# Will this change to a Trainium2 kernel pass its check?

The kernel runs 3 model parts in a row (amd135, samvit, qwen05) on the 8 cores of one Trainium2 chip. It is written with Tile and Bass and kept as a source tree under src/, which a build step joins into one file. The check builds it, runs it in the instruction-level simulator with the race detector on, and compares the outputs with a reference. The source before the change passes.

## The change

~~~diff
--- a/src/amd135/feed.py
+++ b/src/amd135/feed.py
@@ -33,7 +33,7 @@
     nc, s, sb = k.nc, k.s, k.sb
     outproj.mix_operand(k, nc.scalar.copy, nc.scalar.wait_ge, 0)
     outproj.mix_operand(k, nc.scalar.copy, nc.scalar.wait_ge, 1)
-    nc.scalar.wait_ge(s.summed, 2)
+    nc.scalar.wait_ge(s.widened, 2)
     norm.square(k, sb.x[:], sb.hid[:].rearrange("p a f -> p (a f)")[:, 0:768], st)
     nc.scalar.wait_ge(s.scaled, 1)
     for n in range(PIECES):
@@ -43,17 +43,16 @@
     mlp.hid_out(k, PIECES - 1)
 def dve(k, st, gain, last):
     nc, s, sb = k.nc, k.s, k.sb
-    for i in range(2):
-        nc.vector.wait_ge(s.joined, i + 1)
-        outproj.residual(k, i, i, s.summed, sb.xn)
+    outproj.add_residual(k, sb.xn, (0, 1), s.joined, 1, s.summed)
     for i in range(2):
         norm.gain_blocks(k, sb.hT2, gain, i, 2 + i)
+    outproj.add_residual(k, sb.x, (0, 1), s.joined, 1, s.widened)
     nc.vector.wait_ge(s.scaled, 1)
     for n in range(PIECES):
         mlp.gate_times_up(k, n, st[:, 4:5])
-    for i, bank in enumerate(DOWN):
-        nc.vector.wait_ge(s.down_done, 2 * (PIECES - 1) + i + 1)
-        outproj.residual(k, bank, i, s.summed_f, sb.xb, not last)
+    outproj.add_residual(k, sb.xb, DOWN, s.down_done, 2 * PIECES - 1, s.next_in)
+    if not last:
+        outproj.add_residual(k, sb.x, DOWN, s.down_done, 2 * PIECES - 1, s.next_x)
 def run(k, layer, w, loads, last):
     s, sb, bank = k.s, k.sb, k.whole
     st, gain = sb.stats_m, sb.gains[:, GAIN_M[layer] : GAIN_M[layer] + 6]
@@ -61,7 +60,7 @@
         (s.mix_flipped, 2): [sb.mixF[:], sb.mixH[:]],
         (s.mix_ready, 2): [],
         (s.joined, 2): [sb.mixT[:], w["o"][:]],
-        (s.summed, 2): [], (s.cleared, 1): [sb.kq[:]],
+        (s.summed, 2): [], (s.widened, 2): [], (s.cleared, 1): [sb.kq[:]],
         (s.squared, 1): [], (s.scaled, 1): [sb.minus_half[:]], (s.pool_step, 3): [],
         (s.flipped, 2): [sb.xn[:]],
         (s.operand, 2): [sb.gains[:]],
@@ -72,8 +71,10 @@
         (s.hid_flipped, PIECES): [sb.hid[:], sb.tables[:]],
         (s.hid_ready, PIECES): [bank[4], bank[5]],
         (s.down_done, 2 * PIECES): [w[6 + 3 * n][:] for n in range(PIECES)] + [sb.hidT[:]],
-        (s.summed_f, 2): [sb.x[:], sb.xb[:], bank[6], bank[7]],
+        (s.next_in, 2): [sb.x[:], sb.xb[:], bank[6], bank[7]],
     }
+    if not last:
+        done[(s.next_x, 2)] = [sb.x[:], bank[6], bank[7]]
     with k.tc.tile_critical(name=f"amd{layer}_feed", done=done):
         pe(k, w, loads)
         act(k, st)
--- a/src/common/outproj.py
+++ b/src/common/outproj.py
@@ -33,13 +33,10 @@
                 p, at = row
                 last = nc.tensor.matmul(out, lhsT=sb.ones[p : p + 1, :], rhs=sb.rows[p : p + 1, at + c.start : at + c.stop], start=False, stop=True)
             last.then_inc(s.joined, 1)
-def residual(k, bank, i, signal, narrow=None, wide=True):
+def add_residual(k, out, banks, ready, first, signal):
     nc, x = k.nc, k.sb.x
-    c = slice(384 * i, 384 * i + 384)
-    ps = k.banks[bank][:, 0:384]
-    if narrow is not None:
-        last = nc.vector.tensor_tensor(narrow[:, c], ps, x[:, c], OP.add)
-    if wide:
-        last = nc.vector.tensor_tensor(x[:, c], ps, x[:, c], OP.add)
-    last.then_inc(signal, 1)
+    for i, bank in enumerate(banks):
+        c = slice(384 * i, 384 * i + 384)
+        nc.vector.wait_ge(ready, first + i)
+        nc.vector.tensor_tensor(out[:, c], k.banks[bank][:, 0:384], x[:, c], OP.add).then_inc(signal, 1)
 
--- a/src/common/signals.py
+++ b/src/common/signals.py
@@ -3,7 +3,7 @@
     "squared scaled pool_step flipped operand "
     "projected evacuated turn_step turned split heads_out values_out "
     "scored maxed rowed row_copied spread raised mixed inverted normed cleared "
-    "mix_flipped mix_ready joined summed summed_f gate_done up_done bent bent_twice hid_done hid_flipped hid_ready down_done "
+    "mix_flipped mix_ready joined summed widened next_in next_x gate_done up_done bent bent_twice hid_done hid_flipped hid_ready down_done "
     "down_step centered aggregated"
 ).split()
 RING = 16
--- a/src/samvit/feed.py
+++ b/src/samvit/feed.py
@@ -41,10 +41,8 @@
         nc.scalar.activation(sb.hid[:, n % 2, :], k.banks[EXPAND[n % 2][0]], ACT.Gelu_apprx_tanh).then_inc(s.hid_done, 1)
 def dve(k, st, gain, bias):
     nc, s, sb = k.nc, k.s, k.sb
-    for i in range(2):
-        nc.vector.wait_ge(s.joined, i + 1)
-        outproj.residual(k, i, i, s.summed)
-    nc.vector.wait_ge(s.summed, 2)
+    outproj.add_residual(k, sb.x, (0, 1), s.joined, 1, s.widened)
+    nc.vector.wait_ge(s.widened, 2)
     norm.moments(k, sb.x, st)
     norm.center(k, sb.x, sb.xn, st)
     for i in range(2):
@@ -53,9 +51,7 @@
         nc.vector.wait_ge(s.hid_flipped, n + 1)
         ps = k.banks[FLIP[n % 2]][:, 0:256].bitcast(BF)
         nc.vector.tensor_copy(sb.hidT[:, n % 3].rearrange("p b t -> p (b t)"), ps).then_inc(s.hid_ready, 1)
-    for i, bank in enumerate(DOWN):
-        nc.vector.wait_ge(s.down_done, 2 * (PIECES - 1) + i + 1)
-        outproj.residual(k, bank, i, s.summed_f, sb.xb, False)
+    outproj.add_residual(k, sb.xb, DOWN, s.down_done, 2 * PIECES - 1, s.next_in)
 def run(k, w, loads):
     s, sb, bank = k.s, k.sb, k.whole
     st = sb.stats_m
@@ -64,7 +60,7 @@
         (s.mix_flipped, 2): [sb.mixF[:], sb.mixH[:]],
         (s.mix_ready, 2): [],
         (s.joined, 2): [sb.mixT[:], w["o"][:]],
-        (s.summed, 2): [],
+        (s.widened, 2): [],
         (s.aggregated, 2): [], (s.squared, 1): [], (s.scaled, 1): [sb.minus_half[:]], (s.pool_step, 1): [],
         (s.centered, 2): [st[:]],
         (s.flipped, 2): [sb.xn[:]],
@@ -74,7 +70,7 @@
         (s.hid_flipped, PIECES): [sb.hid[:], sb.tables[:]],
         (s.hid_ready, PIECES): [bank[4], bank[5]],
         (s.down_done, 2 * PIECES): [w[5 + 2 * n][:] for n in range(PIECES)] + [sb.hidT[:], sb.rows[:], sb.ones[:]],
-        (s.summed_f, 2): [sb.x[:], sb.xb[:], bank[6], bank[7]],
+        (s.next_in, 2): [sb.x[:], sb.xb[:], bank[6], bank[7]],
     }
     with k.tc.tile_critical(name="sam_feed", done=done):
         stream.refill(k, loads, done)
~~~

## Review

The diff rewrites the vector-engine residual adds in src/amd135/feed.py, splitting them over s.summed, s.widened, s.next_in and s.next_x. This look at lines 1 to 80 of that file, the first hunk's file, asks which engines wait on s.summed and what the tensor, scalar and vector engines run in order.

~~~text
$ cat -n src/amd135/feed.py | sed -n '1,80p'
1	from src.common import attention, mlp, norm, outproj, stream
2	from src.common.mlp import DOWN, EXPAND
3	from src.amd135.config import EPS, GAIN_M, PIECES, WIDTH
4	def pe(k, w, loads):
5	    s, sb = k.s, k.sb
6	    outproj.flip_full(k)
7	    outproj.join(k, w["o"], (0, 1, 2, 3))
8	    outproj.flip_half(k)
9	    outproj.join(k, w["o"], (4, 5), None)
10	    for i in range(2):
11	        k.nc.tensor.wait_ge(s.summed, i + 1)
12	        norm.flip_blocks(k, sb.xn, i, 2 + i)
13	    def both(n):
14	        for i, signal in enumerate((s.gate_done, s.up_done)):
15	            stream.arrived(k, w, 4 + 3 * n + i, loads)
16	            mlp.expand(k, n, w[4 + 3 * n + i], EXPAND[n % 2][i], signal, n == 0 and i == 0)
17	    def down(n):
18	        stream.arrived(k, w, 6 + 3 * n, loads)
19	        mlp.contract(k, n, w[6 + 3 * n], n == PIECES - 1)
20	    both(0)
21	    both(1)
22	    mlp.flip_hid(k, 0)
23	    both(2)
24	    down(0)
25	    mlp.flip_hid(k, 1)
26	    both(3)
27	    mlp.flip_hid(k, 2)
28	    down(1)
29	    down(2)
30	    mlp.flip_hid(k, 3)
31	    down(3)
32	def act(k, st):
33	    nc, s, sb = k.nc, k.s, k.sb
34	    outproj.mix_operand(k, nc.scalar.copy, nc.scalar.wait_ge, 0)
35	    outproj.mix_operand(k, nc.scalar.copy, nc.scalar.wait_ge, 1)
36	    nc.scalar.wait_ge(s.summed, 2)
37	    norm.square(k, sb.x[:], sb.hid[:].rearrange("p a f -> p (a f)")[:, 0:768], st)
38	    nc.scalar.wait_ge(s.scaled, 1)
39	    for n in range(PIECES):
40	        mlp.bend_gate(k, n, st[:, 3:4])
41	        if n:
42	            mlp.hid_out(k, n - 1)
43	    mlp.hid_out(k, PIECES - 1)
44	def dve(k, st, gain, last):
45	    nc, s, sb = k.nc, k.s, k.sb
46	    for i in range(2):
47	        nc.vector.wait_ge(s.joined, i + 1)
48	        outproj.residual(k, i, i, s.summed, sb.xn)
49	    for i in range(2):
50	        norm.gain_blocks(k, sb.hT2, gain, i, 2 + i)
51	    nc.vector.wait_ge(s.scaled, 1)
52	    for n in range(PIECES):
53	        mlp.gate_times_up(k, n, st[:, 4:5])
54	    for i, bank in enumerate(DOWN):
55	        nc.vector.wait_ge(s.down_done, 2 * (PIECES - 1) + i + 1)
56	        outproj.residual(k, bank, i, s.summed_f, sb.xb, not last)
57	def run(k, layer, w, loads, last):
58	    s, sb, bank = k.s, k.sb, k.whole
59	    st, gain = sb.stats_m, sb.gains[:, GAIN_M[layer] : GAIN_M[layer] + 6]
60	    done = {
61	        (s.mix_flipped, 2): [sb.mixF[:], sb.mixH[:]],
62	        (s.mix_ready, 2): [],
63	        (s.joined, 2): [sb.mixT[:], w["o"][:]],
64	        (s.summed, 2): [], (s.cleared, 1): [sb.kq[:]],
65	        (s.squared, 1): [], (s.scaled, 1): [sb.minus_half[:]], (s.pool_step, 3): [],
66	        (s.flipped, 2): [sb.xn[:]],
67	        (s.operand, 2): [sb.gains[:]],
68	        (s.gate_done, PIECES): [w[4 + 3 * n][:] for n in range(PIECES)],
69	        (s.up_done, PIECES): [w[5 + 3 * n][:] for n in range(PIECES)] + [sb.hT2[:]],
70	        (s.bent, PIECES): [], (s.bent_twice, PIECES): [],
71	        (s.hid_done, PIECES): [sb.gated[:], st[:], bank[0], bank[2]],
72	        (s.hid_flipped, PIECES): [sb.hid[:], sb.tables[:]],
73	        (s.hid_ready, PIECES): [bank[4], bank[5]],
74	        (s.down_done, 2 * PIECES): [w[6 + 3 * n][:] for n in range(PIECES)] + [sb.hidT[:]],
75	        (s.summed_f, 2): [sb.x[:], sb.xb[:], bank[6], bank[7]],
76	    }
77	    with k.tc.tile_critical(name=f"amd{layer}_feed", done=done):
78	        pe(k, w, loads)
79	        act(k, st)
80	        norm.scale(k, st, WIDTH, EPS, True)
~~~

On the tensor engine s.summed is awaited at lines 10-11, on the scalar engine at line 36; lines 16 and 19 then start mlp.expand into EXPAND and mlp.contract. The new second add reads banks 0 and 1 after norm.gain_blocks, so this look at mlp, called and imported there, asks which banks EXPAND and DOWN name and what mlp.expand awaits.

~~~text
$ cat -n src/common/mlp.py | sed -n '1,70p'
1	from src.common.kinds import ACT, BF, OP
2	EXPAND, FLIP, DOWN = ((0, 1), (2, 3)), (4, 5), (6, 7)
3	def expand(k, n, w, bank, signal, first_waits, row=None):
4	    nc, sb, s = k.nc, k.sb, k.s
5	    if n >= 2:
6	        nc.tensor.wait_ge(s.hid_done, n - 1)
7	    for b in range(6):
8	        if first_waits and b in (0, 3):
9	            nc.tensor.wait_ge(s.operand, 1 + b // 3)
10	        last = nc.tensor.matmul(k.banks[bank], lhsT=sb.hT2[:, b, :], rhs=w[:, b, :], start=b == 0, stop=b == 5 and row is None)
11	    if row is not None:
12	        p, c = row
13	        last = nc.tensor.matmul(k.banks[bank], lhsT=sb.ones[p : p + 1, :], rhs=sb.rows[p : p + 1, c : c + 512], start=False, stop=True)
14	    last.then_inc(signal, 1)
15	def flip_hid(k, n):
16	    nc, sb, s = k.nc, k.sb, k.s
17	    nc.tensor.wait_ge(s.hid_done, n + 1)
18	    if n >= 2:
19	        nc.tensor.wait_ge(s.hid_ready, n - 1)
20	    ps = k.banks[FLIP[n % 2]][:, 0:256].bitcast(BF)
21	    for b in range(4):
22	        last = nc.tensor.transpose(ps[:, b * 128 : b * 128 + 128], sb.hid[:, n % 2, b * 128 : b * 128 + 128], sb.ident)
23	    last.then_inc(s.hid_flipped, 1)
24	def contract(k, n, w, last_piece, row=None):
25	    nc, sb, s = k.nc, k.sb, k.s
26	    nc.tensor.wait_ge(s.hid_ready, n + 1)
27	    for i, bank in enumerate(DOWN):
28	        c = slice(i * 384, i * 384 + 384)
29	        for b in range(4):
30	            last = nc.tensor.matmul(
31	                k.banks[bank][:, 0:384], lhsT=sb.hidT[:, n % 3, b, :], rhs=w[:, b, c],
32	                start=n == 0 and b == 0, stop=last_piece and b == 3 and row is None,
33	            )
34	        if last_piece and row is not None:
35	            p, at = row
36	            last = nc.tensor.matmul(k.banks[bank][:, 0:384], lhsT=sb.ones[p : p + 1, :], rhs=sb.rows[p : p + 1, at + c.start : at + c.stop], start=False, stop=True)
37	        last.then_inc(s.down_done, 1)
38	def bend_gate(k, n, half_scale):
39	    nc, sb, s = k.nc, k.sb, k.s
40	    nc.scalar.wait_ge(s.gate_done, n + 1)
41	    if n >= 2:
42	        nc.scalar.wait_ge(s.hid_done, n - 1)
43	    nc.scalar.activation(sb.gated[:, n % 2, :], k.banks[EXPAND[n % 2][0]], ACT.Tanh, scale=half_scale).then_inc(s.bent, 1)
44	def hid_out(k, n):
45	    nc, sb, s = k.nc, k.sb, k.s
46	    nc.scalar.wait_ge(s.hid_flipped, n + 1)
47	    ps = k.banks[FLIP[n % 2]][:, 0:256].bitcast(BF)
48	    nc.scalar.copy(sb.hidT[:, n % 3].rearrange("p b t -> p (b t)"), ps).then_inc(s.hid_ready, 1)
49	def gate_times_up(k, n, half_square):
50	    nc, sb, s = k.nc, k.sb, k.s
51	    g, u = (k.banks[b] for b in EXPAND[n % 2])
52	    t = sb.gated[:, n % 2, :]
53	    nc.vector.wait_ge(s.bent, n + 1)
54	    nc.vector.scalar_tensor_tensor(t, t, 1.0, g, OP.add, OP.mult).then_inc(s.bent_twice, 1)
55	    nc.vector.wait_ge(s.bent_twice, n + 1)
56	    nc.vector.wait_ge(s.up_done, n + 1)
57	    if n >= 2:
58	        nc.vector.wait_ge(s.hid_flipped, n - 1)
59	    nc.vector.scalar_tensor_tensor(sb.hid[:, n % 2, :], t, half_square, u, OP.mult, OP.mult).then_inc(s.hid_done, 1)
~~~

EXPAND is (0,1),(2,3) and DOWN (6,7) at mlp.py line 2; the first piece writes bank 0 and waits for s.operand 1, then 2, at lines 8-9. Hazard one: banks 0 and 1 overwritten under the late add. Hazards two and three: sb.x ordering, and semaphore counts. norm.gain_blocks, from feed.py line 50, comes next: does it raise s.operand, and on which engine?

~~~text
$ cat -n src/common/norm.py | sed -n '1,60p'
1	from src.common.kinds import ACT, BF, OP
2	def square(k, x, junk, st):
3	    k.nc.scalar.activation(junk, x, ACT.Square, accum_out=st[:, 0:1]).then_inc(k.s.squared, 1)
4	def scale(k, st, width, eps, halves):
5	    nc, s, n = k.nc, k.s, st.shape[0]
6	    nc.gpsimd.wait_ge(s.squared, 1)
7	    nc.gpsimd.tensor_scalar(st[:, 1:2], st[:, 0:1], 1.0 / width, eps, OP.mult, OP.add).then_inc(s.pool_step, 1)
8	    nc.gpsimd.wait_ge(s.pool_step, 1)
9	    last = nc.gpsimd.tensor_tensor(st[:, 2:3], st[:, 1:2], k.sb.minus_half[0:n], OP.pow)
10	    if halves:
11	        last.then_inc(s.pool_step, 1)
12	        nc.gpsimd.wait_ge(s.pool_step, 2)
13	        nc.gpsimd.tensor_scalar(st[:, 3:4], st[:, 2:3], 0.5, None, OP.mult).then_inc(s.pool_step, 1)
14	        nc.gpsimd.wait_ge(s.pool_step, 3)
15	        last = nc.gpsimd.tensor_tensor(st[:, 4:5], st[:, 3:4], st[:, 2:3], OP.mult)
16	    last.then_inc(s.scaled, 1)
17	def flip_blocks(k, x, i, bank):
18	    ps = k.banks[bank].bitcast(BF)
19	    for b in range(3):
20	        c = (3 * i + b) * 128
21	        last = k.nc.tensor.transpose(ps[:, b * 128 : b * 128 + 128], x[:, c : c + 128], k.sb.ident)
22	    last.then_inc(k.s.flipped, 1)
23	def gain_blocks(k, hT, gain, i, bank):
24	    nc, s = k.nc, k.s
25	    nc.vector.wait_ge(s.flipped, i + 1)
26	    ps = k.banks[bank][:, 0:192].bitcast(BF).rearrange("p (b t) -> p b t", b=3)
27	    g = gain[:, 3 * i : 3 * i + 3].unsqueeze(2).to_broadcast([128, 3, 128])
28	    nc.vector.tensor_tensor(hT[:, 3 * i : 3 * i + 3, :], ps, g, OP.mult).then_inc(s.operand, 1)
29	def moments(k, x, st):
30	    nc, s = k.nc, k.s
31	    for i in range(2):
32	        nc.vector.bn_stats(st[:, 6 * i : 6 * i + 6], x[:, 384 * i : 384 * i + 384]).then_inc(s.aggregated, 1)
33	    nc.vector.wait_ge(s.aggregated, 2)
34	    nc.vector.bn_aggr(st[:, 12:14], st[:, 0:12]).then_inc(s.squared, 1)
35	def deviation_scale(k, st, eps):
36	    nc, s = k.nc, k.s
37	    nc.gpsimd.wait_ge(s.squared, 1)
38	    nc.gpsimd.tensor_scalar(st[:, 14:15], st[:, 13:14], eps, None, OP.add).then_inc(s.pool_step, 1)
39	    nc.gpsimd.wait_ge(s.pool_step, 1)
40	    nc.gpsimd.tensor_tensor(st[:, 15:16], st[:, 14:15], k.sb.minus_half[:], OP.pow).then_inc(s.scaled, 1)
41	def center(k, x, xn, st):
42	    nc, s = k.nc, k.s
43	    nc.vector.wait_ge(s.scaled, 1)
44	    for i in range(2):
45	        c = slice(384 * i, 384 * i + 384)
46	        nc.vector.tensor_scalar(xn[:, c], x[:, c], st[:, 12:13], st[:, 15:16], OP.subtract, OP.mult).then_inc(s.centered, 1)
47	def gain_bias_blocks(k, hT, gain, bias, i, bank):
48	    nc, s = k.nc, k.s
49	    nc.vector.wait_ge(s.flipped, i + 1)
50	    ps = k.banks[bank][:, 0:192].bitcast(BF)
51	    for b in range(3):
52	        n = 3 * i + b
53	        last = nc.vector.tensor_scalar(hT[:, n, :], ps[:, b * 128 : b * 128 + 128], gain[:, n : n + 1], bias[:, n : n + 1], OP.mult, OP.add)
54	    last.then_inc(s.operand, 1)
~~~

The tensor engine's first piece depends on s.operand, per mlp.py lines 8-9. Beyond the norm source, the complete list of users of the touched semaphores matters: which lines in src raise or await s.operand, s.summed, s.summed_f and s.joined, and does any file outside the diff still use outproj.residual or s.summed?

~~~text
$ grep -rnE 's\.operand|s\.summed|s\.joined|s\.scaled|outproj\.residual|next_in|next_x|widened' src
src/samvit/feed.py:45:        nc.vector.wait_ge(s.joined, i + 1)
src/samvit/feed.py:46:        outproj.residual(k, i, i, s.summed)
src/samvit/feed.py:47:    nc.vector.wait_ge(s.summed, 2)
src/samvit/feed.py:58:        outproj.residual(k, bank, i, s.summed_f, sb.xb, False)
src/samvit/feed.py:66:        (s.joined, 2): [sb.mixT[:], w["o"][:]],
src/samvit/feed.py:67:        (s.summed, 2): [],
src/samvit/feed.py:68:        (s.aggregated, 2): [], (s.squared, 1): [], (s.scaled, 1): [sb.minus_half[:]], (s.pool_step, 1): [],
src/samvit/feed.py:71:        (s.operand, 2): [sb.gains[:]],
src/samvit/feed.py:77:        (s.summed_f, 2): [sb.x[:], sb.xb[:], bank[6], bank[7]],
src/samvit/heads.py:10:    done[(s.operand, 2)] += [sb.gains[:], sb.minus_half[:], st[:]]
src/samvit/heads.py:12:    done |= {(s.aggregated, 2): [], (s.squared, 1): [], (s.scaled, 1): [], (s.pool_step, 1): [], (s.centered, 2): [sb.xb[:]], (s.flipped, 2): []}
src/schedule.py:68:        return [(w[first], s.joined, 2)] + now(w, *rest)
src/common/norm.py:16:    last.then_inc(s.scaled, 1)
src/common/norm.py:28:    nc.vector.tensor_tensor(hT[:, 3 * i : 3 * i + 3, :], ps, g, OP.mult).then_inc(s.operand, 1)
src/common/norm.py:40:    nc.gpsimd.tensor_tensor(st[:, 15:16], st[:, 14:15], k.sb.minus_half[:], OP.pow).then_inc(s.scaled, 1)
src/common/norm.py:43:    nc.vector.wait_ge(s.scaled, 1)
src/common/norm.py:54:    last.then_inc(s.operand, 1)
src/common/mlp.py:9:            nc.tensor.wait_ge(s.operand, 1 + b // 3)
src/common/outproj.py:35:            last.then_inc(s.joined, 1)
src/common/attention.py:121:    k.nc.gpsimd.wait_ge(k.s.scaled, 1)
src/common/qkv.py:9:            nc.tensor.wait_ge(s.operand, 1 + b // 3)
src/common/qkv.py:56:        nc.scalar.wait_ge(s.scaled, 1)
src/common/qkv.py:97:        (s.operand, 2): [],
src/amd135/feed.py:11:        k.nc.tensor.wait_ge(s.summed, i + 1)
src/amd135/feed.py:36:    nc.scalar.wait_ge(s.summed, 2)
src/amd135/feed.py:38:    nc.scalar.wait_ge(s.scaled, 1)
src/amd135/feed.py:47:        nc.vector.wait_ge(s.joined, i + 1)
src/amd135/feed.py:48:        outproj.residual(k, i, i, s.summed, sb.xn)
src/amd135/feed.py:51:    nc.vector.wait_ge(s.scaled, 1)
src/amd135/feed.py:56:        outproj.residual(k, bank, i, s.summed_f, sb.xb, not last)
src/amd135/feed.py:63:        (s.joined, 2): [sb.mixT[:], w["o"][:]],
src/amd135/feed.py:64:        (s.summed, 2): [], (s.cleared, 1): [sb.kq[:]],
src/amd135/feed.py:65:        (s.squared, 1): [], (s.scaled, 1): [sb.minus_half[:]], (s.pool_step, 3): [],
src/amd135/feed.py:67:        (s.operand, 2): [sb.gains[:]],
src/amd135/feed.py:75:        (s.summed_f, 2): [sb.x[:], sb.xb[:], bank[6], bank[7]],
src/amd135/heads.py:9:    done[(s.operand, 2)] += [sb.gains[:], sb.minus_half[:]]
src/amd135/heads.py:10:    done |= {(s.squared, 1): [], (s.scaled, 1): [], (s.pool_step, 1): [], (s.flipped, 2): []}
~~~

norm.py line 28 raises s.operand per gain block on the vector engine, and feed.py line 50 runs both blocks before the moved add, so mlp.py line 9 can let bank 0 be written earlier. The list leaves outproj.residual callers in the two feed files. stream.arrived, from feed.py line 15, precedes that write: does it wait for anything of the moved add?

~~~text
$ cat -n src/common/stream.py | sed -n '1,60p'
1	from src.common.arena import ring_piece
2	UNITS = (0, 3, 6, 9) + tuple(range(12, 36, 2))
3	class Piece:
4	    def __init__(self, k, name, place, shape, loads, unit=None):
5	        self.tensor = ring_piece(k.nc, k.arena, name, UNITS[place] if unit is None else unit, shape)
6	        self.place = place
7	        self.loads = [(cut(self.tensor), src) for cut, src in loads]
8	    def __getitem__(self, index):
9	        return self.tensor[index]
10	def rows_of(src):
11	    return src.rearrange("(b p) n -> p b n", p=128)
12	def whole(t):
13	    return t[:]
14	def head_rows(src):
15	    heads = src.rearrange("(j t e) n -> e j t n", j=4, t=3)
16	    return [
17	        (lambda t: t[0:64, 0:4, :], heads[:, :, 0, :]), (lambda t: t[64:128, 0:4, :], heads[:, :, 2, :]),
18	        (lambda t: t[0:64, 4:6, :], heads[:, 0:4:2, 1, :]), (lambda t: t[64:128, 4:6, :], heads[:, 1:4:2, 1, :]),
19	    ]
20	def start(k, name, loads):
21	    done = {}
22	    with k.tc.tile_critical(name=name, done=done):
23	        refill(k, loads, done)
24	def arrived(k, w, place, loads):
25	    if any(piece is w[place] for piece, _, _ in loads):
26	        k.nc.tensor.wait_ge(k.s.ring[w[place].place], 16 * len(w[place].loads))
27	def refill(k, loads, done):
28	    for piece, signal, count in loads:
29	        if signal is not None:
30	            k.nc.sync.wait_ge(signal, count)
31	        sem = k.s.ring[piece.place]
32	        for out, src in piece.loads:
33	            k.nc.sync.dma_start(out=out, in_=src).then_inc(sem, 16)
34	        done[(sem, 16 * len(piece.loads))] = [piece[:]]
~~~

Line 68 of src/schedule.py names s.joined 2 as the release of a weight slot, printed by the semaphore search. The open point is whether a weight load that stream.arrived waits for could be tied to the moved add. Which events does the schedule attach to the loads of the amd135 feed weights?

~~~text
$ cat -n src/schedule.py | sed -n '40,110p'
40	    qwen_load.small_tables(k)
41	def store(k, out):
42	    k.nc.sync.dma_start(out=out[:, :].rearrange("(r p) f -> p r f", r=8), in_=k.sb.gather[:])
43	def transformer(k, heads, attend, feed, shared=(), beside=None, between=None):
44	    with exchange.open_attention(k, shared) as cc:
45	        heads()
46	        exchange.send_heads(k, cc)
47	        if beside:
48	            beside(cc)
49	        attend()
50	        exchange.send_full_mix(k, cc)
51	        exchange.send_half_mix(k, cc)
52	    if between:
53	        between()
54	    feed()
55	def run(tc, ins, outs):
56	    nc = tc.nc
57	    arena = open_arena(nc)
58	    k = SimpleNamespace(tc=tc, nc=nc, ins=ins, outs=outs, arena=arena, sb=arena.sb, banks=arena.banks, whole=arena.whole, s=open_signals(tc))
59	    a0, a1, w = amd_loads.pieces(k, 0), amd_loads.pieces(k, 1), sam_loads.pieces(k)
60	    s = k.s
61	    def now(w, *places):
62	        return [(w[p], None, 0) for p in places]
63	    def heard(w, *places):
64	        first, *rest = places
65	        return [(w[first], s.scored, 1)] + now(w, *rest)
66	    def joined(w, *places):
67	        first, *rest = places
68	        return [(w[first], s.joined, 2)] + now(w, *rest)
69	    with tc.manual_schedule(engines=IN_ORDER):
70	        k.pid = nc.gpsimd.partition_id()
71	        k.odd = k.pid % 2
72	        prologue(k)
73	        stream.start(k, "stream", now(a0, *"kqvo"))
74	        transformer(
75	            k, lambda: amd_heads.run(k, 0, a0, []),
76	            lambda: amd_attend.run(k, 0, heard(a0, *range(4, 12))),
77	            lambda: amd_feed.run(k, 0, a0, joined(a0, 12, 13, 14, 15) + now(a1, *"kqvo"), False),
78	            beside=lambda cc: later_tables(k), between=lambda: consts.gains_to_columns(k, k.sb.gains_late, 38, 24, 5),
79	        )
80	        transformer(
81	            k, lambda: amd_heads.run(k, 1, a1, []),
82	            lambda: amd_attend.run(k, 1, heard(a1, *range(4, 12))),
83	            lambda: amd_feed.run(k, 1, a1, joined(a1, 12, 13, 14, 15) + now(w, *"kqvo"), True),
84	        )
85	        transformer(
86	            k, lambda: sam_heads.run(k, w, []),
87	            lambda: sam_attend.run(k, heard(w, 4, 5, 6, 7, 8, 9)),
88	            lambda: sam_feed.run(k, w, joined(w, *range(10, 16))),
89	            shared=[k.sb.gather], beside=lambda cc: exchange.gather_rows(k, cc, exchange.SLOTS, k.sb.xb[:]), between=lambda: store(k, outs[0]),
90	        )
91	    q = open_plan(k)
92	    qwen_load.weights(k, q)
93	    qwen.cache_transposes(k, q)
94	    qwen.share_input(k, q)
95	    with exchange.open_exchange(k, [k.sb.gather], 1) as cc:
96	        exchange.gather_rows(k, cc, 0, k.sb.xb[:])
97	    store(k, outs[1])
98	    qwen.qkv(k, q)
99	    qwen.own_tokens(k, q)
100	    qwen.attention(k, q)
101	    qwen.out_project(k, q)
102	    qwen.share_h(k, q)
103	    qwen.feed_forward(k, q)
104	    qwen.collect(k, q)
~~~

The diff adds three names and drops summed_f in src/common/signals.py, so the count of semaphores grows, which is the hazard of shared or exhausted semaphores. How are the names turned into semaphores, and does a limit stand there?

~~~text
$ cat -n src/common/signals.py | sed -n '1,60p'
1	from types import SimpleNamespace
2	NAMES = (
3	    "squared scaled pool_step flipped operand "
4	    "projected evacuated turn_step turned split heads_out values_out "
5	    "scored maxed rowed row_copied spread raised mixed inverted normed cleared "
6	    "mix_flipped mix_ready joined summed summed_f gate_done up_done bent bent_twice hid_done hid_flipped hid_ready down_done "
7	    "down_step centered aggregated"
8	).split()
9	RING = 16
10	def open_signals(tc):
11	    s = SimpleNamespace(**{n: tc.alloc_semaphore(n) for n in NAMES})
12	    s.ring = [tc.alloc_semaphore(f"ring{i}") for i in range(RING)]
13	    return s
~~~

stream.arrived waits where the piece is in the loads given, and schedule.py lines 77 and 83 give amd135 feed places 12 to 15 and the next layer's pieces, so places 4 and 5 bring no wait. signals.py shows a plain allocation. Where are banks placed, and do banks 0 and 1 stand alone?

~~~text
$ grep -rnE 'banks|whole|open_arena|psum|PSUM' src/common/arena.py
60:def open_arena(nc):
75:    twos = [nc.alloc_psum_tensor(f"banks{i}{i + 1}", [128, 1024], F32) for i in (0, 2)]
76:    ones = [nc.alloc_psum_tensor(f"bank{i}", [128, 512], F32) for i in range(4, 8)]
77:    banks = [t[:, c : c + 512] for t in twos for c in (0, 512)] + [t[:] for t in ones]
78:    whole = [t[:] for t in twos for _ in range(2)] + [t[:] for t in ones]
79:    return SimpleNamespace(base=base, total=total, start=start, sb=put, banks=banks, whole=whole)
~~~

The diff puts sb.x, bank 6 and bank 7 under both s.next_in and s.next_x in one done dictionary, a refusal hazard. tile_critical is called with it at feed.py line 77. Where in the library is tile_critical defined, and where does it handle done?

~~~text
$ grep -rnE 'tile_critical|done\b.*(items|dict)|_critical_done' lib/concourse
(library or docs, not printed)
~~~

arena.py lines 75 and 77 give banks 0 and 1 the two halves of one PSUM tensor, so bank 0 of the first expansion is the bank the moved add reads. The library search pointed to tile_rust.pyi line 849 for tile_critical and its done. What does done require of its entries, and does it refuse a tile listed twice?

~~~text
$ cat -n lib/concourse/tile_rust.pyi | sed -n '849,925p'
(library or docs, not printed)
~~~

Still open on the tensor engine's side is what mlp.expand overwrites. Which banks does outproj.join write, and where is s.joined raised?

~~~text
$ cat -n src/common/outproj.py | sed -n '1,50p'
1	from src.common.kinds import BF, OP
2	def flip_full(k):
3	    nc, sb, s = k.nc, k.sb, k.s
4	    ps = k.banks[2][:, 0:256].bitcast(BF)
5	    flat = sb.mixF[:].rearrange("p r f -> p (r f)")
6	    for b in range(4):
7	        last = nc.tensor.transpose(ps[:, b * 128 : b * 128 + 128], flat[:, b * 128 : b * 128 + 128], sb.ident)
8	    last.then_inc(s.mix_flipped, 1)
9	def flip_half(k):
10	    nc, sb, s = k.nc, k.sb, k.s
11	    ps = k.banks[3][:, 0:128].bitcast(BF)
12	    for r in range(8):
13	        j, p = r // 2, r % 2
14	        rows, c = slice(64 * (j % 2), 64 * (j % 2) + 64), 128 * (j // 2) + 64 * p
15	        last = nc.tensor.transpose(ps[rows, c : c + 64], sb.mixH[:, r, :], sb.ident[0:64, 0:64])
16	    last.then_inc(s.mix_flipped, 1)
17	def mix_operand(k, copy, wait, part):
18	    sb, s = k.sb, k.s
19	    wait(s.mix_flipped, part + 1)
20	    lo, hi = ((0, 4), (4, 6))[part]
21	    ps = k.banks[2 + part][:, 0 : 64 * (hi - lo)].bitcast(BF)
22	    copy(sb.mixT[:, lo:hi, :].rearrange("p b t -> p (b t)"), ps).then_inc(s.mix_ready, 1)
23	def join(k, w, blocks, row=None):
24	    nc, sb, s = k.nc, k.sb, k.s
25	    nc.tensor.wait_ge(s.mix_ready, 1 if blocks[0] == 0 else 2)
26	    for n in range(2):
27	        c = slice(n * 384, n * 384 + 384)
28	        out = k.banks[n][:, 0:384]
29	        for b in blocks:
30	            last = nc.tensor.matmul(out, lhsT=sb.mixT[:, b, :], rhs=w[:, b, c], start=b == 0, stop=b == 5 and row is None)
31	        if blocks[-1] == 5:
32	            if row is not None:
33	                p, at = row
34	                last = nc.tensor.matmul(out, lhsT=sb.ones[p : p + 1, :], rhs=sb.rows[p : p + 1, at + c.start : at + c.stop], start=False, stop=True)
35	            last.then_inc(s.joined, 1)
36	def residual(k, bank, i, signal, narrow=None, wide=True):
37	    nc, x = k.nc, k.sb.x
38	    c = slice(384 * i, 384 * i + 384)
39	    ps = k.banks[bank][:, 0:384]
40	    if narrow is not None:
41	        last = nc.vector.tensor_tensor(narrow[:, c], ps, x[:, c], OP.add)
42	    if wide:
43	        last = nc.vector.tensor_tensor(x[:, c], ps, x[:, c], OP.add)
44	    last.then_inc(signal, 1)
~~~

outproj.py line 28 shows outproj.join fills columns 0 to 383 of banks 0 and 1, and line 35 raises s.joined. The stub shows a done signature without rules on repeated tiles. Do the docs, by their lines on done, refuse a tile listed under two semaphores, as s.next_in and s.next_x list sb.x?

~~~text
$ grep -rnE 'done=|`done`|done entr|entry of done|in done' docs
(library or docs, not printed)
~~~

The docs page 02-tile.md line 147 answered that a tile under several keys counts as finished when all are reached, so the double listing of sb.x is allowed; line 118 says that Tile puts no wait of its own between two instructions of the section body. The open question for the check: does the detector report the tensor engine's bank 0 write against the moved vector add?

## Verdict

1. In src/amd135/feed.py the change leaves the xn add before norm.gain_blocks and moves the x add, which also reads banks 0 and 1 (arena.py 75-77, outproj.py 39), behind both gain blocks.
2. Before, outproj.residual made both adds and then raised s.summed (outproj.py 41-44). feed.py 10-11 made the tensor engine wait for count 1 before the first flip and count 2 before the second, so the reads of bank 0 ended before the first flip, those of bank 1 before the second, and both before the expansion.
3. Now s.summed follows the xn add alone. mlp.expand of piece 0 writes bank 0 (mlp.py 2, 10) after s.operand 1 (line 9), raised by the first gain block (norm.py 28), ahead of the x add on the vector engine. Bank 1 is written after s.operand 2, also ahead of it. s.widened is awaited in the diff by the scalar engine.
4. No other wait helps: places 4 and 5 are absent from the feed's loads (schedule.py 77, 83; stream.py 25), and hid_done is awaited from piece 2 (mlp.py 5). Tile puts no wait of its own between two instructions of the body (02-tile.md 118).
5. sb.x: square waits for s.widened 2, closed by the diff. A cycle: flips need s.summed, which precedes the gain blocks; closed. Double listing is allowed (02-tile.md 147). The grep shows no residual caller outside the two feeds. A limit on semaphores stays open, weighed low.
6. Banks 0 and 1 are overwritten while the x add may read them: data race.

Forecast: data race.

## The check

~~~text
tile_stack_amd135_samvit_qwen05.py: 27 modules, 1358 lines
E   concourse.bass_interp.WorkerRaceCondition: Worker process crashed during simulation: 1 (exit code 1), 2 (exit code 1), 3 (exit code 1), 4 (exit code 1), 5 (exit code 1), 7 (exit code 1), 8 (exit code 1)
E   Worker 1 raised bass_rust.PsumBankConflict: PSUM bank conflict (core 0): DVE READ(banks01) and the earlier PE WRITE(banks01) both use PSUM bank 0, partitions 0-31, and nothing orders them: the earlier instruction is PE instruction #244 and engine DVE is only synchronized with PE instructions through #240. Two engines may not access one 2048-byte PSUM bank within the same 32-partition quadrant at the same time, reads included and whether or not their bytes overlap (here partitions 0-127 on PE and 0-127 on DVE): the bank is one single-ported RAM per partition and the hardware does not arbitrate. On trn2 the NEFF runs to completion and NRT reports TRAINIUM_NC_ERROR_TYPE_PSUM_COLLISION (NRT_EXEC_COMPLETED_WITH_ERR, code 1004), a colliding read can return corrupted data and a colliding Activation or DVE write is mostly dropped; measured for every pairing of a PE write, an Activation read or write and a DVE read or write in one block, clean across quadrants and across banks. Order the two with a semaphore wait, or put them on different banks. (neuron-cc's scheduler fences such pairs, i
E   Prior Instruction I-790 :  PE Matmult wait:S[operand]>=4 out=[dt.float32@banks01_set:[[1024, 128], [1, 512]]] in=[dt.bfloat16@timed_kernel/amd0_gate0_145_set+1536:[[3072, 128], [1, 512]], dt.bfloat16@timed_kernel/hT2_113_set+384:[[768, 128], [1, 128]]] start_tensor_calc=False stop_tensor_calc=False tile_size=(128, 128) tile_position=(0, 0)  layer=timed_kernel
E   Current Instruction I-945 : DVE TensorTensor wait:S[joined]>=1 out=[dt.float32@timed_kernel/x_94_set:[[768, 128], [1, 384]]] in=[dt.float32@banks01_set:[[1024, 128], [1, 384]], dt.float32@timed_kernel/x_94_set:[[768, 128], [1, 384]]] op=AluOpType.add  update:S[widened]++1 layer=timed_kernel
E   Prior WRITE AP: PhysicalAccessPattern(ap=[[1024, 128], [1, 512]], offset=0, dtype=dt.float32, dynamic_ap_info=None, memref='banks01', memsetref='banks01_set', shape_register=None, bass_ap=None)
E   Current READ AP: PhysicalAccessPattern(ap=[[1024, 128], [1, 384]], offset=0, dtype=dt.float32, dynamic_ap_info=None, memref='banks01', memsetref='banks01_set', shape_register=None, bass_ap=None)
E   Prior Instruction Traceback:
E     File "test_sim_stack_amd135_samvit_qwen05.py", line 1161, in test_tile_stack_amd135_samvit_qwen05
E       _rtest()
E     File "test_sim_stack_amd135_samvit_qwen05.py", line 867, in test_tile_stack_amd135_samvit_qwen05
E       _ret = tile_stack_amd135_samvit_qwen05_kernel(tc, ins, outs)
E     File "src/main.py:16, in tile_stack_amd135_samvit_qwen05_kernel
E       schedule__run(tc, ins, outs)
E     File "src/schedule.py:74, in schedule__run
E       schedule__transformer(
E     File "src/schedule.py:54, in schedule__transformer
E       feed()
E     File "src/schedule.py:77, in <lambda>
E       lambda: amd135_feed__run(k, 0, a0, joined(a0, 12, 13, 14, 15) + now(a1, *"kqvo"), False),
E     File "src/amd135/feed.py:79, in amd135_feed__run
E       amd135_feed__pe(k, w, loads)
E     File "src/amd135/feed.py:20, in amd135_feed__pe
E       both(0)
E     File "src/amd135/feed.py:16, in both
E       common_mlp__expand(k, n, w[4 + 3 * n + i], common_mlp__EXPAND[n % 2][i], signal, n == 0 and i == 0)
E     File "src/common/mlp.py:10, in common_mlp__expand
E       last = nc.tensor.matmul(k.banks[bank], lhsT=sb.hT2[:, b, :], rhs=w[:, b, :], start=b == 0, stop=b == 5 and row is None)
E   Current Instruction Traceback:
E     File "test_sim_stack_amd135_samvit_qwen05.py", line 1161, in test_tile_stack_amd135_samvit_qwen05
E       _rtest()
E     File "test_sim_stack_amd135_samvit_qwen05.py", line 867, in test_tile_stack_amd135_samvit_qwen05
E       _ret = tile_stack_amd135_samvit_qwen05_kernel(tc, ins, outs)
E     File "src/main.py:16, in tile_stack_amd135_samvit_qwen05_kernel
E       schedule__run(tc, ins, outs)
E     File "src/schedule.py:74, in schedule__run
E       schedule__transformer(
E     File "src/schedule.py:54, in schedule__transformer
E       feed()
E     File "src/schedule.py:77, in <lambda>
E       lambda: amd135_feed__run(k, 0, a0, joined(a0, 12, 13, 14, 15) + now(a1, *"kqvo"), False),
...
E       common_outproj__add_residual(k, sb.x, (0, 1), s.joined, 1, s.widened)
E     File "src/common/outproj.py:41, in common_outproj__add_residual
E       nc.vector.tensor_tensor(out[:, c], k.banks[bank][:, 0:384], x[:, c], common_kinds__OP.add).then_inc(signal, 1)
E   (The other workers' errors are in this exception's `raised`, and on stderr.)
1 failed
~~~

## Finding the cause

The run answered yes: the detector stopped on a tensor-engine Matmult write of bank 0, waiting for S[operand]>=4, against the vector add that raises widened. A wait on s.widened is the likely cure. Where the layer is not the last, the diff's final sb.x add raises s.next_x, while the sb.xb add raises s.next_in; what does amd135/heads.py, shown by the semaphore search, read of sb.x and sb.xb?

~~~text
$ cat -n src/amd135/heads.py | sed -n '1,40p'
1	from src.common import norm, qkv, stream
2	from src.amd135.config import EPS, GAIN_A, WIDTH
3	def run(k, layer, w, loads):
4	    nc, sb, s = k.nc, k.sb, k.s
5	    st, gain = sb.stats_a, sb.gains[:, GAIN_A[layer] : GAIN_A[layer] + 6]
6	    done = qkv.finished(k, w, True)
7	    done[(s.projected, 6)] += [st[:]]
8	    done[(s.split, 4)] += [sb.xb[:], sb.x[:], sb.xn[:]]
9	    done[(s.operand, 2)] += [sb.gains[:], sb.minus_half[:]]
10	    done |= {(s.squared, 1): [], (s.scaled, 1): [], (s.pool_step, 1): [], (s.flipped, 2): []}
11	    with k.tc.tile_critical(name=f"amd{layer}_heads", done=done):
12	        stream.refill(k, loads, done)
13	        for i in range(2):
14	            norm.flip_blocks(k, sb.xb, i, 6 + i)
15	        norm.square(k, sb.x[:], sb.xn[:, 0:768], st)
16	        norm.scale(k, st, WIDTH, EPS, False)
17	        for i in range(2):
18	            norm.gain_blocks(k, sb.hT, gain, i, 6 + i)
19	        qkv.pe(k, w, None)
20	        qkv.act(k, st[:, 2:3])
21	        qkv.dve(k, True)
~~~

The next section's dependence on sb.x or sb.xb matters because s.next_x is reached later than s.next_in. Beyond amd135/heads.py, which lines in src read or write sb.x and sb.xb, and which sections list them?

~~~text
$ grep -rnE 'sb\.xb?\b' src
src/qwen05/layer.py:33:        exchange.send(cc, 0, q.t_rows_in[:], sb.xb[1:32:2, :], "R p f -> S p R f", q.t_rows_in[:], repeat=True)
src/samvit/feed.py:44:    outproj.add_residual(k, sb.x, (0, 1), s.joined, 1, s.widened)
src/samvit/feed.py:46:    norm.moments(k, sb.x, st)
src/samvit/feed.py:47:    norm.center(k, sb.x, sb.xn, st)
src/samvit/feed.py:54:    outproj.add_residual(k, sb.xb, DOWN, s.down_done, 2 * PIECES - 1, s.next_in)
src/samvit/feed.py:73:        (s.next_in, 2): [sb.x[:], sb.xb[:], bank[6], bank[7]],
src/samvit/heads.py:11:    done[(s.turned, 4)] += [sb.x[:]]
src/samvit/heads.py:12:    done |= {(s.aggregated, 2): [], (s.squared, 1): [], (s.scaled, 1): [], (s.pool_step, 1): [], (s.centered, 2): [sb.xb[:]], (s.flipped, 2): []}
src/samvit/heads.py:15:        norm.moments(k, sb.xb, st)
src/samvit/heads.py:17:        norm.center(k, sb.xb, xn, st)
src/samvit/heads.py:18:        nc.scalar.copy(sb.x[:], sb.xb[:])
src/schedule.py:26:    nc.scalar.dma_start(out=sb.xb[:], in_=ins["amd135_x"][:, :])
src/schedule.py:31:    nc.vector.tensor_copy(sb.x[:], sb.xb[:])
src/schedule.py:89:            shared=[k.sb.gather], beside=lambda cc: exchange.gather_rows(k, cc, exchange.SLOTS, k.sb.xb[:]), between=lambda: store(k, outs[0]),
src/schedule.py:96:        exchange.gather_rows(k, cc, 0, k.sb.xb[:])
src/common/outproj.py:37:    nc, x = k.nc, k.sb.x
src/amd135/feed.py:37:    norm.square(k, sb.x[:], sb.hid[:].rearrange("p a f -> p (a f)")[:, 0:768], st)
src/amd135/feed.py:49:    outproj.add_residual(k, sb.x, (0, 1), s.joined, 1, s.widened)
src/amd135/feed.py:53:    outproj.add_residual(k, sb.xb, DOWN, s.down_done, 2 * PIECES - 1, s.next_in)
src/amd135/feed.py:55:        outproj.add_residual(k, sb.x, DOWN, s.down_done, 2 * PIECES - 1, s.next_x)
src/amd135/feed.py:74:        (s.next_in, 2): [sb.x[:], sb.xb[:], bank[6], bank[7]],
src/amd135/feed.py:77:        done[(s.next_x, 2)] = [sb.x[:], bank[6], bank[7]]
src/amd135/heads.py:8:    done[(s.split, 4)] += [sb.xb[:], sb.x[:], sb.xn[:]]
src/amd135/heads.py:14:            norm.flip_blocks(k, sb.xb, i, 6 + i)
src/amd135/heads.py:15:        norm.square(k, sb.x[:], sb.xn[:, 0:768], st)
~~~

The patch is to touch the tensor-engine part of amd135/feed.py. Do lines 1 to 60 of that file stand as the diff gives them, with both(n) at lines 13 to 16 unchanged?

~~~text
$ cat -n src/amd135/feed.py | sed -n '1,60p'
1	from src.common import attention, mlp, norm, outproj, stream
2	from src.common.mlp import DOWN, EXPAND
3	from src.amd135.config import EPS, GAIN_M, PIECES, WIDTH
4	def pe(k, w, loads):
5	    s, sb = k.s, k.sb
6	    outproj.flip_full(k)
7	    outproj.join(k, w["o"], (0, 1, 2, 3))
8	    outproj.flip_half(k)
9	    outproj.join(k, w["o"], (4, 5), None)
10	    for i in range(2):
11	        k.nc.tensor.wait_ge(s.summed, i + 1)
12	        norm.flip_blocks(k, sb.xn, i, 2 + i)
13	    def both(n):
14	        for i, signal in enumerate((s.gate_done, s.up_done)):
15	            stream.arrived(k, w, 4 + 3 * n + i, loads)
16	            mlp.expand(k, n, w[4 + 3 * n + i], EXPAND[n % 2][i], signal, n == 0 and i == 0)
17	    def down(n):
18	        stream.arrived(k, w, 6 + 3 * n, loads)
19	        mlp.contract(k, n, w[6 + 3 * n], n == PIECES - 1)
20	    both(0)
21	    both(1)
22	    mlp.flip_hid(k, 0)
23	    both(2)
24	    down(0)
25	    mlp.flip_hid(k, 1)
26	    both(3)
27	    mlp.flip_hid(k, 2)
28	    down(1)
29	    down(2)
30	    mlp.flip_hid(k, 3)
31	    down(3)
32	def act(k, st):
33	    nc, s, sb = k.nc, k.s, k.sb
34	    outproj.mix_operand(k, nc.scalar.copy, nc.scalar.wait_ge, 0)
35	    outproj.mix_operand(k, nc.scalar.copy, nc.scalar.wait_ge, 1)
36	    nc.scalar.wait_ge(s.widened, 2)
37	    norm.square(k, sb.x[:], sb.hid[:].rearrange("p a f -> p (a f)")[:, 0:768], st)
38	    nc.scalar.wait_ge(s.scaled, 1)
39	    for n in range(PIECES):
40	        mlp.bend_gate(k, n, st[:, 3:4])
41	        if n:
42	            mlp.hid_out(k, n - 1)
43	    mlp.hid_out(k, PIECES - 1)
44	def dve(k, st, gain, last):
45	    nc, s, sb = k.nc, k.s, k.sb
46	    outproj.add_residual(k, sb.xn, (0, 1), s.joined, 1, s.summed)
47	    for i in range(2):
48	        norm.gain_blocks(k, sb.hT2, gain, i, 2 + i)
49	    outproj.add_residual(k, sb.x, (0, 1), s.joined, 1, s.widened)
50	    nc.vector.wait_ge(s.scaled, 1)
51	    for n in range(PIECES):
52	        mlp.gate_times_up(k, n, st[:, 4:5])
53	    outproj.add_residual(k, sb.xb, DOWN, s.down_done, 2 * PIECES - 1, s.next_in)
54	    if not last:
55	        outproj.add_residual(k, sb.x, DOWN, s.down_done, 2 * PIECES - 1, s.next_x)
56	def run(k, layer, w, loads, last):
57	    s, sb, bank = k.s, k.sb, k.whole
58	    st, gain = sb.stats_m, sb.gains[:, GAIN_M[layer] : GAIN_M[layer] + 6]
59	    done = {
60	        (s.mix_flipped, 2): [sb.mixF[:], sb.mixH[:]],
~~~

The file stands as the diff gives it, with both(n) unchanged. amd135/heads.py lines 8-15 flip sb.xb through banks 6 and 7 and square sb.x, feed.py line 74 lists both tensors and both banks under s.next_in, and line 77 lists sb.x and the banks under s.next_x. The run is to show whether waits for s.widened 1 and 2 before the two piece-0 expansions order the bank accesses.

The detector names tensor-engine Matmult I-790 from mlp.py line 10, writing PSUM bank 0, and vector TensorTensor I-945 from outproj.py line 41, reading bank 0 and raising widened. feed.py line 11 has the tensor engine await s.summed, which now follows the xn add alone. norm.gain_blocks at line 48 then raises s.operand, and that count frees the piece-0 expansion of feed.py line 16, while the sb.x add of line 49, still to read banks 0 and 1, comes later on the vector engine. The diff's move of that add behind the gain blocks set it off: before, both adds preceded the s.summed increment. The cure has the piece-0 gate expansion await s.widened 1 (bank 0) and the up expansion s.widened 2 (bank 1).

~~~diff
--- a/src/amd135/feed.py
+++ b/src/amd135/feed.py
@@ -13,6 +13,8 @@
     def both(n):
         for i, signal in enumerate((s.gate_done, s.up_done)):
             stream.arrived(k, w, 4 + 3 * n + i, loads)
+            if n == 0:
+                k.nc.tensor.wait_ge(s.widened, i + 1)
             mlp.expand(k, n, w[4 + 3 * n + i], EXPAND[n % 2][i], signal, n == 0 and i == 0)
     def down(n):
         stream.arrived(k, w, 6 + 3 * n, loads)
~~~

The check likely passes: bank 0 is written after s.widened 1 and bank 1 after s.widened 2. No cycle is expected, since the flips and gain blocks come before these waits and the moved add needs s.joined, raised earlier. The xn add and flips stay ahead of the x add.

~~~text
tile_stack_amd135_samvit_qwen05.py: 27 modules, 1360 lines
Relative error of output 0 in the simulator: 6.249e-03
Relative error of output 1 in the simulator: 7.863e-03
Relative error of output 2 in the simulator: 8.676e-03
1 passed
~~~

## Why

In src/amd135/feed.py the change puts the sb.x add, which reads PSUM banks 0 and 1, after both norm.gain_blocks calls. s.summed now follows the sb.xn add alone and the gain blocks raise s.operand, so both counts come before the sb.x add. mlp.expand of piece 0 could then write bank 0 while that add was still to read it. The run stopped with PsumBankConflict under WorkerRaceCondition, naming a gate Matmult of piece 0 and the add that raises s.widened. With tensor-engine waits for s.widened 1 and 2 the check passed; the runs do not isolate bank 1.

In the amd135 feed, piece 0's overwrite of banks 0 and 1 held where the tensor engine first awaited a count raised by each bank's last residual add, and failed at bank 0 where the awaited counts preceded it.

Read before the verdict: src/amd135/feed.py:1-80, src/common/mlp.py:1-70, src/common/norm.py:1-60, src/common/stream.py:1-60, src/schedule.py:40-110, src/common/signals.py:1-60, lib/concourse/tile_rust.pyi:849-925, src/common/outproj.py:1-50.
